# Will this change to a Trainium2 kernel pass its check?

The kernel runs 3 model parts in a row (qwen306, citri, f5) on the 8 cores of one Trainium2 chip. It is written with Tile and Bass and kept as a source tree under src/, which a build step joins into one file. The check builds it, runs it in the instruction-level simulator with the race detector on, and compares the outputs with a reference. The source before the change passes.

## The change

~~~diff
--- a/src/common/consts.py
+++ b/src/common/consts.py
@@ -39,13 +39,13 @@
         self.used[page] += n
         assert self.used[page] <= P, name
         return self.where[name]
-    def load_rows(self, s, sem, vectors, page):
+    def load_rows(self, s, sem, vectors, page, engine=None):
         mark = None
         for name, v in vectors.items():
             flat = v[:] if len(v.shape) == 1 else v[:, :].flatten()
             width = min(P, flat.shape[0])
             _, r, n = self.place(name, page, flat.shape[0] // width)
-            mark = s.dma(sem, self.rows[page][r : r + n, 0:width], flat.rearrange("(r f) -> r f", f=width))
+            mark = s.dma(sem, self.rows[page][r : r + n, 0:width], flat.rearrange("(r f) -> r f", f=width), engine)
         s.ends_at(mark, self.rows[page])
         return mark
     def turn_rows(self, s, page, bank, ready):
--- a/src/qwen306/plan.py
+++ b/src/qwen306/plan.py
@@ -2,7 +2,7 @@
 from src.qwen306.config import GROUPS
 TABLE = {
     **{f"xin{i}": (2048 * i, [P, 1024], BF16) for i in range(8)},
-    "xT": (16384, [P, 2, 8, 128], BF16),
+    "xT": (66048, [P, 4, 8, 128], BF16),
     "ropeA": (20480, [P, 8, 2, 128], BF16),
     "ropeB": (24576, [P, 8, 2, 128], BF16),
     "cos": (32768, [P, 8, 64], BF16),
--- a/src/qwen306/qkv.py
+++ b/src/qwen306/qkv.py
@@ -2,6 +2,16 @@
 from src.common.order import Section
 from src.qwen306.config import D, EPS, HEAD, KT, SCALE, TILES
 ALU, ACT = mybir.AluOpType, mybir.ActivationFunctionType
+def tables(k, s):
+    nc, q = k.nc, k.q
+    for kind in range(2):
+        wide = lambda e: q["gain"][:, 128 * kind + e : 128 * kind + e + 64].unsqueeze(1).to_broadcast([128, 8, 64])
+        for e in (0, 64):
+            nc.vector.tensor_tensor(out=q["ropeA"][:, :, kind, e : e + 64], in0=q["cos"][:], in1=wide(e), op=ALU.mult)
+        nc.vector.scalar_tensor_tensor(out=q["ropeB"][:, :, kind, 0:64], in0=q["sin"][:], scalar=-1.0, in1=wide(64), op0=ALU.mult, op1=ALU.mult)
+        m = s.dve(nc.vector.tensor_tensor(out=q["ropeB"][:, :, kind, 64:128], in0=q["sin"][:], in1=wide(0), op=ALU.mult))
+    s.ends_at(m, q["gain"], q["cos"], q["sin"])
+    return m
 def rope(k, s, i, r, ready, free):
     nc, q = k.nc, k.q
     qk, t1, t2, rop = (q[n][:, i % 2, :] for n in ("qk", "t1", "t2", "rop"))
@@ -29,7 +39,7 @@
         item, loaded = k.stream.use(s, "wqkv")
         w = item.t[:].rearrange("p (k n) -> p k n", k=8)
         pe_t, pe_q, pe_r, ev_t, ev_q, roped, ev_r, rstd = ([None] * 8 for _ in range(8))
-        for t in range(TILES + 2):
+        for t in range(TILES + 4):
             if t < TILES:
                 i = t
                 s.pe.need(ev_t[i - 2] if i > 1 else None)
@@ -37,20 +47,20 @@
                 for kk in range(KT):
                     m = nc.tensor.transpose(xt[:, 128 * kk : 128 * kk + 128], q[f"xin{i}"][:, 128 * kk : 128 * kk + 128], c.ident[:])
                 pe_t[i] = s.pe(m)
-                s.dve.need(pe_t[i], pe_q[i - 2] if i > 1 else None)
-                ev_t[i] = s.dve(nc.vector.tensor_copy(q["xT"][:, i % 2].rearrange("p k n -> p (k n)"), xt))
+                s.dve.need(pe_t[i], pe_q[i - 4] if i > 3 else None)
+                ev_t[i] = s.dve(nc.vector.tensor_copy(q["xT"][:, i % 4].rearrange("p k n -> p (k n)"), xt))
                 s.act.need(rstd[i - 1] if i else None)
                 a = s.act(nc.scalar.activation(q["junkx"][:], q[f"xin{i}"][:], ACT.Square, accum_out=ssx[:, i : i + 1]))
                 s.dve.need(a)
                 a = s.dve(nc.vector.tensor_scalar(out=ex[:, i : i + 1], in0=ssx[:, i : i + 1], scalar1=1.0 / D, scalar2=EPS, op0=ALU.mult, op1=ALU.add))
                 s.pool.need(a)
                 rstd[i] = s.pool(nc.gpsimd.tensor_tensor(out=rx[:, i : i + 1], in0=ex[:, i : i + 1], in1=c.minus_half[:], op=ALU.pow))
-            if 1 <= t <= TILES:
-                i = t - 1
+            if 3 <= t < TILES + 3:
+                i = t - 3
                 s.pe.need(ev_t[i], ev_q[i - 2] if i > 1 else None)
                 acc = ar.bank(2 + i % 2)
                 for kk in range(KT):
-                    m = nc.tensor.matmul(acc, q["xT"][:, i % 2, kk, :], w[:, kk, :], start=kk == 0, stop=kk == KT - 1)
+                    m = nc.tensor.matmul(acc, q["xT"][:, i % 4, kk, :], w[:, kk, :], start=kk == 0, stop=kk == KT - 1)
                 pe_q[i] = s.pe(m)
                 s.act.need(pe_q[i], *([roped[i - 2], ev_q[i - 2]] if i > 1 else []))
                 qk = q["qk"][:, i % 2, :]
@@ -65,10 +75,10 @@
                 m = s.dve(nc.vector.tensor_scalar(out=ssh[:, i, :], in0=ssh[:, i, :], scalar1=1.0 / HEAD, scalar2=eex[:, i : i + 1], op0=ALU.mult, op1=ALU.add))
                 s.pool.need(m)
                 m = s.pool(nc.gpsimd.tensor_tensor(out=ssh[:, i, :], in0=ssh[:, i, :], in1=c.minus_half[:].to_broadcast([128, 3]), op=ALU.pow))
-                s.dve.need(moved)
+                s.dve.need(moved, tables(k, s) if i == 0 else None)
                 roped[i] = rope(k, s, i, ssh[:, i, :], m, pe_r[i - 2] if i > 1 else None)
-            if t >= 2:
-                i = t - 2
+            if t >= 4:
+                i = t - 4
                 s.pe.need(roped[i], ev_r[i - 2] if i > 1 else None)
                 rt = ar.bank16(4 + i % 2)[:, 0:384]
                 for h in range(3):
--- a/src/qwen306/start.py
+++ b/src/qwen306/start.py
@@ -7,12 +7,13 @@
     load_x = lambda s, i: s.dma(k.loads[i], q[f"xin{i}"][:], x[128 * i : 128 * (i + 1), :])
     with Section(k, "qwen_start") as s:
         ident = c.build(s)
-        rows = c.load_rows(s, k.loads[8], {n: ins[f"qwen306_{n}"] for n in ("g_a", "g_qn", "g_kn", "g_m")}, 0)
+        rows = c.load_rows(s, k.loads[8], {n: ins[f"qwen306_{n}"] for n in ("g_a", "g_qn", "g_kn", "g_m")}, 0, nc.scalar)
         xin = [load_x(s, 0)]
         item = k.stream.pump(s, "wqkv", (nc.sync, nc.scalar, nc.scalar))
-        load = lambda sem, out, src: s.dma(k.loads[sem], out, src.rearrange("(i p) f -> p i f", p=128), nc.scalar)
+        xin += [load_x(s, i) for i in range(1, 4)]
+        load = lambda sem, out, src: s.dma(k.loads[sem], out, src.rearrange("(i p) f -> p i f", p=128))
         cs, sn = load(10, q["cos"][:], ins["qwen306_cos"]), load(11, q["sin"][:], ins["qwen306_sin"])
-        xin += [load_x(s, i) for i in range(1, 8)]
+        xin += [load_x(s, i) for i in range(4, 8)]
         for i in range(8):
             s.ends_at(xin[i], q[f"xin{i}"])
         cols = c.turn_rows(s, 0, 6, (ident, rows))
@@ -21,14 +22,9 @@
             m = nc.tensor.matmul(gain[:, 128 * j : 128 * j + 128], *reversed(c.bias_row(n, 0, 128)), start=True, stop=True)
         s.act.need(s.pe(m))
         g = s.act(nc.scalar.copy(q["gain"][:], gain))
-        s.dve.need(g, cs, sn)
-        for kind in range(2):
-            wide = lambda e: q["gain"][:, 128 * kind + e : 128 * kind + e + 64].unsqueeze(1).to_broadcast([128, 8, 64])
-            for e in (0, 64):
-                nc.vector.tensor_tensor(out=q["ropeA"][:, :, kind, e : e + 64], in0=q["cos"][:], in1=wide(e), op=ALU.mult)
-            nc.vector.scalar_tensor_tensor(out=q["ropeB"][:, :, kind, 0:64], in0=q["sin"][:], scalar=-1.0, in1=wide(64), op0=ALU.mult, op1=ALU.mult)
-            m = s.dve(nc.vector.tensor_tensor(out=q["ropeB"][:, :, kind, 64:128], in0=q["sin"][:], in1=wide(0), op=ALU.mult))
-        s.ends_at(m, q["gain"], q["cos"], q["sin"], q["ropeA"], q["ropeB"])
+        s.ends_at(g, q["gain"])
+        s.ends_at(cs, q["cos"])
+        s.ends_at(sn, q["sin"])
         w = item.t[:].rearrange("p (k n) -> p k n", k=8)
         s.dve.need(item.mark, cols)
         for kk in range(8):
~~~

## Review

The change moves xT to offset 66048 with four slots, moves the rope tables into the qkv section, and moves the start loads between queues. The first question is which files make up src/, so that the placement and section code can be found.

~~~text
$ wc -l src/*
    1 src/NAME
  206 src/build.py
   10 src/citri/config.py
   64 src/citri/gate.py
   37 src/citri/halo.py
  107 src/citri/mix.py
   49 src/citri/plan.py
   30 src/common/arena.py
   73 src/common/consts.py
   39 src/common/exchange.py
   14 src/common/kit.py
   24 src/common/norm.py
   45 src/common/order.py
   19 src/common/softmax.py
   44 src/common/stream.py
   90 src/f5/attention.py
    9 src/f5/config.py
   70 src/f5/mlp.py
   24 src/f5/norm.py
   51 src/f5/plan.py
   67 src/f5/setup.py
   12 src/main.py
   63 src/qwen306/attention.py
    9 src/qwen306/config.py
  110 src/qwen306/mlp.py
   54 src/qwen306/oproj.py
   53 src/qwen306/plan.py
   86 src/qwen306/qkv.py
   48 src/qwen306/start.py
   68 src/schedule.py
 1576 total
~~~

The listing showed src/common/order.py and arena.py as the likely homes of ordering and memory. This read asks which offsets and sizes src/qwen306/plan.py gives to the tiles near 66048, 16384, 20480 and 24576.

~~~text
$ cat -n src/qwen306/plan.py | sed -n '1,53p'
1	from src.common.arena import BF16, F32, P
2	from src.qwen306.config import GROUPS
3	TABLE = {
4	    **{f"xin{i}": (2048 * i, [P, 1024], BF16) for i in range(8)},
5	    "xT": (16384, [P, 2, 8, 128], BF16),
6	    "ropeA": (20480, [P, 8, 2, 128], BF16),
7	    "ropeB": (24576, [P, 8, 2, 128], BF16),
8	    "cos": (32768, [P, 8, 64], BF16),
9	    "sin": (33792, [P, 8, 64], BF16),
10	    "gain": (35840, [P, 256], BF16),
11	    "qk": (36864, [P, 2, 384], BF16),
12	    "t1": (38400, [P, 2, 384], BF16),
13	    "t2": (39936, [P, 2, 384], BF16),
14	    "rop": (41472, [P, 2, 384], BF16),
15	    "junkx": (43008, [P, 1024], BF16),
16	    "junk": (28672, [P, 2, 384], BF16),
17	    "stat": (45056, [P, 128], F32),
18	    "qkT": (45568, [P, 3, 1024], BF16),
19	    "V": (51712, [P, 8, 128], BF16),
20	    "prob": (0, [P, 2, 2, 1024], BF16),
21	    "probT": (8192, [P, 2, 2048], BF16),
22	    "mixS": (53760, [P, 2, 8, 2, 64], BF16),
23	    "mixA": (57856, [P, 2, 8, 2, 64], BF16),
24	    "xo": (61952, [P, 1024], BF16),
25	    "xoT": (64000, [P, 8, 128], BF16),
26	    "x2T": (0, [P, 8, 128], F32),
27	    "sqT": (16384, [P, 8, 128], BF16),
28	    "h2T": (18432, [P, 8, 128], BF16),
29	    "hidO": (20480, [P, 12, 128], BF16),
30	    "hidP": (23552, [P, 12, 128], BF16),
31	    "h2P": (8576, [P, 8, 128], BF16),
32	    "partS": (10624, [P, 8, 128], F32),
33	    "partR": (70144, [P, 8, 128], F32),
34	    "sil": (26624, [P, 2, 512], F32),
35	    "rb": (30720, [P, 128], F32),
36	    "y0T": (31232, [P, 8, 128], BF16),
37	    "y0n": (33280, [P, 1024], BF16),
38	    "y0all": (36864, [P, 8, 1024], BF16),
39	}
40	def loads(ins):
41	    def cut(a, b, k):
42	        return lambda t: t[:].rearrange("p (k n) -> p k n", k=k)[:, :, a:b]
43	    def rows(w):
44	        return w.rearrange("(k p) n -> p k n", p=P)
45	    out = [("wqkv", [(cut(0, 256, 8), rows(ins["qwen306_w_q"])), (cut(256, 384, 8), rows(ins["qwen306_w_k"])), (cut(384, 512, 8), rows(ins["qwen306_w_v"]))])]
46	    for j in range(4):
47	        out.append((f"wo{j}", [(cut(0, 1024, 4), rows(ins["qwen306_w_o"][512 * j : 512 * (j + 1), :]))]))
48	    for j in range(GROUPS):
49	        for w in ("gate", "up"):
50	            out.append((f"{w}{j}", [(cut(0, 512, 8), rows(ins[f"qwen306_w_{w}"][:, 512 * j : 512 * (j + 1)]))]))
51	    for j in range(GROUPS):
52	        out.append((f"down{j}", [(cut(0, 1024, 4), rows(ins["qwen306_w_down"][512 * j : 512 * (j + 1), :]))]))
53	    return out
~~~

plan.py puts xoT at 64000 with 2048 bytes, ending at 66048, and partR at 70144 with 4096 bytes, ending at 74240; the four-slot xT covers 66048 to 74240 and therefore overlaps partR. The question now is how order.py tracks waits, ends_at and the section boundary.

~~~text
$ cat -n src/common/order.py | sed -n '1,45p'
1	from typing import NamedTuple
2	class Mark(NamedTuple):
3	    lane: object
4	    n: int
5	class Lane:
6	    def __init__(self, engine, sem):
7	        self.engine, self.sem, self.n, self.seen = engine, sem, 0, {}
8	    def __call__(self, inst):
9	        inst.then_inc(self.sem, 1)
10	        self.n += 1
11	        return Mark(self, self.n)
12	    def need(self, *marks):
13	        for m in marks:
14	            if m is not None and self.seen.get(m.lane, 0) < m.n:
15	                self.engine.wait_ge(m.lane.sem, m.n)
16	                self.seen[m.lane] = m.n
17	class Section:
18	    def __init__(self, kit, name):
19	        self.kit, self.name, nc = kit, name, kit.nc
20	        self.pe = Lane(nc.tensor, kit.sems["pe"])
21	        self.act = Lane(nc.scalar, kit.sems["act"])
22	        self.dve = Lane(nc.vector, kit.sems["dve"])
23	        self.pool = Lane(nc.gpsimd, kit.sems["pool"])
24	        self.sp = Lane(nc.sync, kit.sems["sp"])
25	        self.dmas, self.ends, self.done = {}, {}, {}
26	    def __enter__(self):
27	        self.guard = self.kit.tc.tile_critical(name=self.name, done=self.done)
28	        self.guard.__enter__()
29	        return self
30	    def dma(self, sem, out, in_, engine=None):
31	        lane = self.dmas.setdefault(id(sem), Lane(None, sem))
32	        (engine or self.kit.nc.sync).dma_start(out=out, in_=in_).then_inc(sem, 16)
33	        lane.n += 16
34	        return Mark(lane, lane.n)
35	    def ends_at(self, mark, *tensors):
36	        for t in tensors:
37	            self.ends[id(t)] = (t, mark)
38	    def __exit__(self, *exc):
39	        if exc[0] is None:
40	            for t, mark in self.ends.values():
41	                self.done.setdefault((mark.lane.sem, mark.n), []).append(t[:])
42	            for lane in (self.pe, self.act, self.dve, self.pool, self.sp, *self.dmas.values()):
43	                if lane.n:
44	                    self.done.setdefault((lane.sem, lane.n), [])
45	        return self.guard.__exit__(*exc)
~~~

The overlap of xT with partR from 70144 to 74240 stands as the first hazard. The question for arena.py is how tiles of TABLE are placed in one SBUF buffer, whether overlap is tracked there, and how large the buffer is.

~~~text
$ cat -n src/common/arena.py | sed -n '1,30p'
1	from concourse import mybir
2	BF16, F32 = mybir.dt.bfloat16, mybir.dt.float32
3	P = 128
4	SLOT = 8192
5	SLOTS = 16
6	KEEP = SLOT * SLOTS
7	WORK = KEEP + 6144
8	TOTAL = 207 * 1024
9	class Arena:
10	    def __init__(self, nc, stack):
11	        self.nc = nc
12	        self.base = (nc.sbuf_base + 31) // 32 * 32
13	        stack.enter_context(nc.sbuf_tensor("arena", [P, TOTAL], mybir.dt.uint8))
14	        self.placed = {}
15	        self.ring = [self.at(f"ring{i}", [P, SLOT // 2], BF16, i * SLOT) for i in range(SLOTS)]
16	        self.psum = [nc.alloc_psum_tensor(f"pair{i}", [P, 1024], F32) for i in range(4)]
17	    def at(self, name, shape, dtype, offset):
18	        size = 4 if dtype == F32 else 2
19	        for n in shape[1:]:
20	            size *= n
21	        assert offset + size <= TOTAL, (name, offset, size)
22	        t = self.nc.alloc_sbuf_tensor_at(name, list(shape), dtype, offset=self.base + offset)
23	        self.placed[name] = t
24	        return t
25	    def plan(self, table, prefix):
26	        return {n: self.at(f"{prefix}_{n}", shape, dtype, WORK + off) for n, (off, shape, dtype) in table.items()}
27	    def bank(self, i):
28	        return self.psum[i // 2][:, (i % 2) * 512 : (i % 2 + 1) * 512]
29	    def bank16(self, i):
30	        return self.bank(i).bitcast(BF16)
~~~

arena.py gives WORK = 8192 * 16 + 6144 = 137216 and TOTAL = 211968, so xT ending at 137216 + 74240 = 211456 fits. order.py hands done marks to tile_critical. The question is what start.py leaves in flight and which marks end each tile.

~~~text
$ cat -n src/qwen306/start.py | sed -n '1,48p'
1	from concourse import mybir
2	from src.common.order import Section
3	ALU = mybir.AluOpType
4	def start(k):
5	    nc, ins, q, c = k.nc, k.ins, k.q, k.consts
6	    x = ins["qwen306_x"]
7	    load_x = lambda s, i: s.dma(k.loads[i], q[f"xin{i}"][:], x[128 * i : 128 * (i + 1), :])
8	    with Section(k, "qwen_start") as s:
9	        ident = c.build(s)
10	        rows = c.load_rows(s, k.loads[8], {n: ins[f"qwen306_{n}"] for n in ("g_a", "g_qn", "g_kn", "g_m")}, 0)
11	        xin = [load_x(s, 0)]
12	        item = k.stream.pump(s, "wqkv", (nc.sync, nc.scalar, nc.scalar))
13	        load = lambda sem, out, src: s.dma(k.loads[sem], out, src.rearrange("(i p) f -> p i f", p=128), nc.scalar)
14	        cs, sn = load(10, q["cos"][:], ins["qwen306_cos"]), load(11, q["sin"][:], ins["qwen306_sin"])
15	        xin += [load_x(s, i) for i in range(1, 8)]
16	        for i in range(8):
17	            s.ends_at(xin[i], q[f"xin{i}"])
18	        cols = c.turn_rows(s, 0, 6, (ident, rows))
19	        gain = k.arena.bank(7)[:, 0:256]
20	        for j, n in enumerate(("g_qn", "g_kn")):
21	            m = nc.tensor.matmul(gain[:, 128 * j : 128 * j + 128], *reversed(c.bias_row(n, 0, 128)), start=True, stop=True)
22	        s.act.need(s.pe(m))
23	        g = s.act(nc.scalar.copy(q["gain"][:], gain))
24	        s.dve.need(g, cs, sn)
25	        for kind in range(2):
26	            wide = lambda e: q["gain"][:, 128 * kind + e : 128 * kind + e + 64].unsqueeze(1).to_broadcast([128, 8, 64])
27	            for e in (0, 64):
28	                nc.vector.tensor_tensor(out=q["ropeA"][:, :, kind, e : e + 64], in0=q["cos"][:], in1=wide(e), op=ALU.mult)
29	            nc.vector.scalar_tensor_tensor(out=q["ropeB"][:, :, kind, 0:64], in0=q["sin"][:], scalar=-1.0, in1=wide(64), op0=ALU.mult, op1=ALU.mult)
30	            m = s.dve(nc.vector.tensor_tensor(out=q["ropeB"][:, :, kind, 64:128], in0=q["sin"][:], in1=wide(0), op=ALU.mult))
31	        s.ends_at(m, q["gain"], q["cos"], q["sin"], q["ropeA"], q["ropeB"])
32	        w = item.t[:].rearrange("p (k n) -> p k n", k=8)
33	        s.dve.need(item.mark, cols)
34	        for kk in range(8):
35	            scaled = s.dve(nc.vector.tensor_scalar(out=w[:, kk, :], in0=w[:, kk, :], scalar1=c.col("g_a", kk), scalar2=None, op0=ALU.mult))
36	        s.ends_at(scaled, item.t, k.arena.psum[3])
37	    k.stream.fill("wo3")
38	def turn_vectors(k):
39	    with Section(k, "turn_vectors") as s:
40	        for page in (1, 2):
41	            k.consts.turn_rows(s, page, 5 + page - 1, ())
42	def vectors(k):
43	    ins, c = k.ins, k.consts
44	    with Section(k, "vectors") as s:
45	        vec = lambda b, names: {f"{n}{b}": ins[f"citri_{n}{b}"] for n in names}
46	        c.load_rows(s, k.loads[12], {n: v for b in (0, 1) for n, v in vec(b, ("taps", "g_a", "b_a", "b_down", "b_ex", "ls")).items()}, 1)
47	        f5 = {f"f5_{n}": ins[f"f5_{n}"] for n in ("cond", "b_mod", "b_q", "b_k", "b_v", "b_o", "b_up", "b_down")}
48	        c.load_rows(s, k.loads[13], {**vec(0, ("b_up", "b_sq")), **vec(1, ("b_up", "b_sq")), **f5}, 2)
~~~

The hazards listed so far are xT over partR and the rope table reads of cos, sin and gain in a later section. The question is how qkv.py orders the reads and writes of xT, ropeA, ropeB, qk and the PSUM banks.

~~~text
$ cat -n src/qwen306/qkv.py | sed -n '1,80p'
1	from concourse import mybir
2	from src.common.order import Section
3	from src.qwen306.config import D, EPS, HEAD, KT, SCALE, TILES
4	ALU, ACT = mybir.AluOpType, mybir.ActivationFunctionType
5	def rope(k, s, i, r, ready, free):
6	    nc, q = k.nc, k.q
7	    qk, t1, t2, rop = (q[n][:, i % 2, :] for n in ("qk", "t1", "t2", "rop"))
8	    a, b = q["ropeA"][:, i], q["ropeB"][:, i]
9	    heads = lambda ap, c0, c1: ap.rearrange("p (h e) -> p h e", e=128)[:, :, c0:c1]
10	    for h0, h1, kind in ((0, 2, 0), (2, 3, 1)):
11	        cut = lambda ap, c0, c1: heads(ap, c0, c1)[:, h0:h1, :]
12	        wide = lambda ap, c0, c1: ap[:, kind : kind + 1, c0:c1].to_broadcast([128, h1 - h0, c1 - c0])
13	        nc.vector.tensor_tensor(out=cut(t1, 0, 128), in0=cut(qk, 0, 128), in1=wide(a, 0, 128), op=ALU.mult)
14	        nc.vector.tensor_tensor(out=cut(t2, 0, 64), in0=cut(qk, 64, 128), in1=wide(b, 0, 64), op=ALU.mult)
15	        m = s.dve(nc.vector.tensor_tensor(out=cut(t2, 64, 128), in0=cut(qk, 0, 64), in1=wide(b, 64, 128), op=ALU.mult))
16	    s.dve.need(m, free)
17	    m = s.dve(nc.vector.tensor_tensor(out=rop, in0=t1, in1=t2, op=ALU.add))
18	    s.dve.need(m, ready)
19	    for h in range(3):
20	        x = rop[:, 128 * h : 128 * h + 128]
21	        m = s.dve(nc.vector.tensor_scalar(out=x, in0=x, scalar1=r[:, h : h + 1], scalar2=SCALE if h == 2 else None, op0=ALU.mult, **({"op1": ALU.mult} if h == 2 else {})))
22	    return m
23	def qkv(k):
24	    nc, q, c, ar = k.nc, k.q, k.consts, k.arena
25	    st = q["stat"]
26	    ssx, ex, rx, eex = (st[:, 8 * i : 8 * i + 8] for i in range(4))
27	    ssh = st[:, 32:56].rearrange("p (i h) -> p i h", h=3)
28	    with Section(k, "qwen_qkv") as s:
29	        item, loaded = k.stream.use(s, "wqkv")
30	        w = item.t[:].rearrange("p (k n) -> p k n", k=8)
31	        pe_t, pe_q, pe_r, ev_t, ev_q, roped, ev_r, rstd = ([None] * 8 for _ in range(8))
32	        for t in range(TILES + 2):
33	            if t < TILES:
34	                i = t
35	                s.pe.need(ev_t[i - 2] if i > 1 else None)
36	                xt = ar.bank16(i % 2)
37	                for kk in range(KT):
38	                    m = nc.tensor.transpose(xt[:, 128 * kk : 128 * kk + 128], q[f"xin{i}"][:, 128 * kk : 128 * kk + 128], c.ident[:])
39	                pe_t[i] = s.pe(m)
40	                s.dve.need(pe_t[i], pe_q[i - 2] if i > 1 else None)
41	                ev_t[i] = s.dve(nc.vector.tensor_copy(q["xT"][:, i % 2].rearrange("p k n -> p (k n)"), xt))
42	                s.act.need(rstd[i - 1] if i else None)
43	                a = s.act(nc.scalar.activation(q["junkx"][:], q[f"xin{i}"][:], ACT.Square, accum_out=ssx[:, i : i + 1]))
44	                s.dve.need(a)
45	                a = s.dve(nc.vector.tensor_scalar(out=ex[:, i : i + 1], in0=ssx[:, i : i + 1], scalar1=1.0 / D, scalar2=EPS, op0=ALU.mult, op1=ALU.add))
46	                s.pool.need(a)
47	                rstd[i] = s.pool(nc.gpsimd.tensor_tensor(out=rx[:, i : i + 1], in0=ex[:, i : i + 1], in1=c.minus_half[:], op=ALU.pow))
48	            if 1 <= t <= TILES:
49	                i = t - 1
50	                s.pe.need(ev_t[i], ev_q[i - 2] if i > 1 else None)
51	                acc = ar.bank(2 + i % 2)
52	                for kk in range(KT):
53	                    m = nc.tensor.matmul(acc, q["xT"][:, i % 2, kk, :], w[:, kk, :], start=kk == 0, stop=kk == KT - 1)
54	                pe_q[i] = s.pe(m)
55	                s.act.need(pe_q[i], *([roped[i - 2], ev_q[i - 2]] if i > 1 else []))
56	                qk = q["qk"][:, i % 2, :]
57	                moved = s.act(nc.scalar.copy(qk, acc[:, 0:384]))
58	                for h in range(3):
59	                    sums = s.act(nc.scalar.activation(q["junk"][:, i % 2, 128 * h : 128 * h + 128], acc[:, 128 * h : 128 * h + 128], ACT.Square, accum_out=ssh[:, i, h : h + 1]))
60	                s.act.need(rstd[i])
61	                ev_q[i] = s.act(nc.scalar.activation(q["V"][:, i, :], acc[:, 384:512], ACT.Identity, scale=rx[:, i : i + 1]))
62	                s.dve.need(sums)
63	                ee = s.dve(nc.vector.tensor_scalar(out=eex[:, i : i + 1], in0=ex[:, i : i + 1], scalar1=EPS, scalar2=None, op0=ALU.mult))
64	                s.dve.need(ee)
65	                m = s.dve(nc.vector.tensor_scalar(out=ssh[:, i, :], in0=ssh[:, i, :], scalar1=1.0 / HEAD, scalar2=eex[:, i : i + 1], op0=ALU.mult, op1=ALU.add))
66	                s.pool.need(m)
67	                m = s.pool(nc.gpsimd.tensor_tensor(out=ssh[:, i, :], in0=ssh[:, i, :], in1=c.minus_half[:].to_broadcast([128, 3]), op=ALU.pow))
68	                s.dve.need(moved)
69	                roped[i] = rope(k, s, i, ssh[:, i, :], m, pe_r[i - 2] if i > 1 else None)
70	            if t >= 2:
71	                i = t - 2
72	                s.pe.need(roped[i], ev_r[i - 2] if i > 1 else None)
73	                rt = ar.bank16(4 + i % 2)[:, 0:384]
74	                for h in range(3):
75	                    m = nc.tensor.transpose(rt[:, 128 * h : 128 * h + 128], q["rop"][:, i % 2, 128 * h : 128 * h + 128], c.ident[:])
76	                pe_r[i] = s.pe(m)
77	                s.dve.need(pe_r[i])
78	                ev_r[i] = s.dve(nc.vector.tensor_copy(q["qkT"][:, :, 128 * i : 128 * i + 128], rt.rearrange("p (h n) -> p h n", h=3)))
79	        k.stream.free(s, "wqkv", pe_q[7])
80	        for i in range(TILES):
~~~

The order of sections and of the three layers is not yet shown by any printed line. The question for schedule.py is which sections run before and after the qwen start and qkv sections and how the plans share the work region.

~~~text
$ cat -n src/schedule.py | sed -n '1,68p'
1	from src.citri import gate as citri_gate
2	from src.citri import halo
3	from src.citri import plan as cplan
4	from src.citri.mix import mix
5	from src.common.exchange import exchange
6	from src.f5 import attention as f5_attention
7	from src.f5 import mlp as f5_mlp
8	from src.f5 import plan as fplan
9	from src.f5.setup import modulation
10	from src.qwen306 import mlp as qmlp
11	from src.qwen306 import plan as qplan
12	from src.qwen306.attention import attention
13	from src.qwen306.oproj import own_x
14	from src.qwen306.qkv import qkv
15	from src.qwen306.start import start, turn_vectors, vectors
16	def plans(k):
17	    k.q, k.t, k.f = k.arena.plan(qplan.TABLE, "q"), k.arena.plan(cplan.TABLE, "c"), k.arena.plan(fplan.TABLE, "f")
18	    for loads in (qplan.loads, cplan.loads, fplan.loads):
19	        k.stream.plan(loads(k.ins))
20	def run(k):
21	    plans(k)
22	    qwen(k)
23	    citri(k)
24	    f5(k)
25	def qwen(k):
26	    q = k.q
27	    start(k)
28	    qkv(k)
29	    own_x(k)
30	    k.stream.fill("cup02")
31	    vectors(k)
32	    halves = [tuple(q[n][:, h].rearrange("p r h t -> p r (h t)") for n in ("mixA", "mixS")) for h in range(2)]
33	    with exchange(k, q["mixA"][:]) as x:
34	        attention(k)
35	        x.all_to_all(halves, "R p S f -> S p R f")
36	    turn_vectors(k)
37	    qmlp.own_pass(k)
38	    k.stream.fill("cup10")
39	    qmlp.partner_pass(k)
40	    with exchange(k, k.t["eA"][:]) as x:
41	        qmlp.finish(k)
42	        halo.edges(k)
43	        halo.gather(k, x)
44	    qmlp.collect(k)
45	def citri(k):
46	    mix(k, 0)
47	    k.stream.fill("fwo0")
48	    citri_gate.gate(k, 0)
49	    qmlp.store(k)
50	    k.stream.fill("fdown0")
51	    mix(k, 1)
52	    modulation(k)
53	    citri_gate.gate(k, 1)
54	    k.stream.fill("fdown3")
55	def f5(k):
56	    f = k.f
57	    with exchange(k, f["hA"][:]) as x:
58	        f5_attention.enter(k)
59	        x.all_gather(f["hA"][:].rearrange("p r k t -> p r (k t)"), f["hS"][:].rearrange("p k t -> p (k t)"), "R p f -> S p R f")
60	    citri_gate.turn_out(k)
61	    with exchange(k, f["mA"][:]) as x:
62	        f5_attention.attention(k)
63	        x.all_to_all([(f["mA"][:], f["mS"][:])], "R p S t -> S p R t")
64	    citri_gate.store(k)
65	    with exchange(k, f["y2all"][:], stream="out") as x:
66	        f5_mlp.mlp(k)
67	        x.to_zero(f["y2all"][:], f["y2n"][:])
68	    f5_mlp.store(k)
~~~

start.py line 36 ends psum[3] at a DVE mark, and the change drops the DVE wait on g at line 24, so bank 7 read by ACT at line 23 may lose its end; schedule.py runs qkv right after start. The section's closing lines after line 80 of qkv.py decide the end marks of xT and the rope tables, and they were cut off at line 80. The question is which mark ends each of these tiles.

~~~text
$ cat -n src/qwen306/qkv.py | sed -n '78,86p'
78	                ev_r[i] = s.dve(nc.vector.tensor_copy(q["qkT"][:, :, 128 * i : 128 * i + 128], rt.rearrange("p (h n) -> p h n", h=3)))
79	        k.stream.free(s, "wqkv", pe_q[7])
80	        for i in range(TILES):
81	            s.ends_at(roped[i], q[f"xin{i}"])
82	        s.ends_at(pe_q[7], q["xT"], ar.psum[0])
83	        s.ends_at(roped[7], *(q[n] for n in ("qk", "ropeA", "ropeB", "t1", "t2", "junk", "junkx", "stat")), c.minus_half)
84	        s.ends_at(pe_r[7], q["rop"], c.ident)
85	        s.ends_at(ev_r[7], q["qkT"], ar.psum[2])
86	        s.ends_at(ev_q[7], q["V"], ar.psum[1])
~~~

qkv.py line 82 ends xT at pe_q[7] and line 83 ends ropeA and ropeB at roped[7]. The order of sections rests on tile_critical with its done argument, whose definition no printed line has shown; docs/ may explain the rules for done lists and in-order engines. The question is which doc lines describe tile_critical.

~~~text
$ grep -rnE 'tile_critical|done=' docs
(library or docs, not printed)
~~~

The docs grep pointed to docs/trainium-docs/programming-models/02-tile.md lines 118 to 160 for sections with done. The question is what an entry waits for and what a listed tensor's mark has to cover.

~~~text
$ cat -n docs/trainium-docs/programming-models/02-tile.md | sed -n '112,174p'
(library or docs, not printed)
~~~

By 02-tile.md lines 153-154, an instruction in a section with done= gets waits from Tile for earlier work on its tensors, and later code that depends on such a section's use of a listed tile waits for the listed value; at a section's edges this ordering also holds between tensors that alloc_sbuf_tensor_at placed on shared bytes under different names. By schedule.py lines 28 to 34, own_x (oproj.py), vectors (start.py) and attention (attention.py) follow qkv. The question for attention.py is which banks, engines and waits its first uses of pair 3 have.

~~~text
$ cat -n src/qwen306/attention.py | sed -n '1,63p'
1	from src.common.order import Section
2	from src.common.softmax import RowStats, exp_rows, normalize
3	from src.qwen306.config import A_TILES, B_TILES, TILES
4	def place_of(q, i):
5	    if i in A_TILES:
6	        j = 2 * (i - 3)
7	        return q["mixS"][:, 0, j : j + 2, :, :], 2
8	    j = 16 * B_TILES.index(i)
9	    return q["mixS"][:, 1, :, :, j : j + 16], 8
10	def attention(k):
11	    nc, q, c, ar = k.nc, k.q, k.consts, k.arena
12	    st = q["stat"]
13	    rows = RowStats(st[:, 64:128], 16)
14	    tiles = [*A_TILES, *B_TILES]
15	    with Section(k, "qwen_attention") as s:
16	        exp, norm, turned, back, mixed, out = {}, {}, {}, {}, {}, {}
17	        for t in range(TILES + 2):
18	            if t < TILES:
19	                i = tiles[t]
20	                n = i + 1
21	                for h in range(2):
22	                    u = 2 * t + h
23	                    pair = ar.psum[h]
24	                    s.pe.need(exp.get(u - 2))
25	                    for c0 in range(0, n * 128, 512):
26	                        c1 = min(c0 + 512, n * 128)
27	                        last = c1 == n * 128
28	                        m = nc.tensor.matmul(pair[:, c0:c1], q["qkT"][:, h, 128 * i : 128 * i + 128], q["qkT"][:, 2, c0:c1], start=True, stop=not last)
29	                    m = s.pe(nc.tensor.matmul(pair[:, 128 * i : n * 128], c.ident[:], c.mask[:], start=False, stop=True))
30	                    p = q["prob"][:, t % 2, h, 0 : n * 128]
31	                    exp[u] = exp_rows(k, s, rows, u, pair[:, 0 : n * 128], p, m, turned.get(t - 2))
32	            if 1 <= t <= TILES:
33	                i = tiles[t - 1]
34	                norm[t - 1] = normalize(k, s, rows, 2 * t - 2, [q["prob"][:, (t - 1) % 2, h, 0 : (i + 1) * 128] for h in range(2)], [exp[2 * t - 2], exp[2 * t - 1]])
35	                s.pe.need(norm[t - 1])
36	                for b in range(0, i + 1, 4):
37	                    kts = range(b, min(b + 4, i + 1))
38	                    bank = ar.bank16(4 + b // 4)
39	                    s.pe.need(back.get((t - 2, b)), back.get((t - 3, b)))
40	                    for kt in kts:
41	                        for h in range(2):
42	                            m = nc.tensor.transpose(bank[:, 256 * (kt - b) + 128 * h : 256 * (kt - b) + 128 * h + 128], q["prob"][:, (t - 1) % 2, h, 128 * kt : 128 * kt + 128], c.ident[:])
43	                    turned[t - 1] = s.pe(m)
44	                    on_dve = b == 0 and t % 2 == 0
45	                    mover = s.dve if on_dve else s.act
46	                    mover.need(turned[t - 1], mixed.get(t - 3))
47	                    dst, src = q["probT"][:, (t - 1) % 2, 256 * b : 256 * (kts[-1] + 1)], bank[:, 0 : 256 * len(kts)]
48	                    back[t - 1, b] = mover(nc.vector.tensor_copy(dst, src) if on_dve else nc.scalar.copy(dst, src))
49	            if t >= 2:
50	                i = tiles[t - 2]
51	                s.pe.need(back[t - 2, 0], back.get((t - 2, 4)), out.get(t - 4))
52	                acc = ar.bank(6 + t % 2)[:, 0:256]
53	                for kt in range(i + 1):
54	                    m = nc.tensor.matmul(acc, q["V"][:, kt, :], q["probT"][:, t % 2, 256 * kt : 256 * kt + 256], start=kt == 0, stop=kt == i)
55	                mixed[t - 2] = s.pe(m)
56	                s.act.need(mixed[t - 2])
57	                dst, ns = place_of(q, i)
58	                out[t - 2] = s.act(nc.scalar.copy(dst, acc.rearrange("p (h s t) -> p s h t", h=2, s=ns)))
59	        s.ends_at(turned[7], q["prob"], q["qkT"], c.ident, c.mask)
60	        s.ends_at(mixed[7], q["probT"], q["V"], ar.psum[2])
61	        s.ends_at(norm[7], st)
62	        s.ends_at(exp[15], ar.psum[0], ar.psum[1])
63	        s.ends_at(out[7], q["mixS"], ar.psum[3])
~~~

attention.py line 52 selects bank 6 or 7, and the matmul at line 54 is a later write of it. The overlap of xT with partR remains; the question for mlp.py, which schedule.py imports as qmlp, is what precedes the exchange of partR and when partR is written and read.

~~~text
$ cat -n src/qwen306/mlp.py | sed -n '46,110p'
46	        if m8 % 4 == 3:
47	            last = s.pe(m)
48	            each(m8 // 4, last)
49	    return last
50	def own_pass(k):
51	    nc, q, ar = k.nc, k.q, k.arena
52	    with exchange(k, q["h2P"][:]) as x:
53	        with Section(k, "qwen_own") as s:
54	            h = oproj(k, s)
55	            s.ends_at(h[-1], ar.psum[2])
56	            last, prod = gate_up(k, s, q["h2T"], q["hidO"], h, False)
57	            s.ends_at(last, q["h2T"])
58	            s.ends_at(prod[-1], q["hidO"])
59	            blank_edges(k, s)
60	        x.to_partner(q["h2P"][:], q["h2T"][:])
61	def partner_pass(k):
62	    nc, q, ar = k.nc, k.q, k.arena
63	    with exchange(k, q["partR"][:]) as x:
64	        with Section(k, "qwen_partner") as s:
65	            last, prod = gate_up(k, s, q["h2P"], q["hidP"], [None] * KT, True)
66	            s.ends_at(last, q["h2P"])
67	            out = []
68	            def keep(b, mark):
69	                s.act.need(mark)
70	                out.append(s.act(nc.scalar.copy(flat(q["partS"][:, 4 * b : 4 * b + 4, :]), ar.bank(4 + b))))
71	            last = down(k, s, q["hidP"], prod, 2, keep)
72	            s.ends_at(last, q["hidP"], *(k.stream.items[f"down{j}"].t for j in range(GROUPS)))
73	            s.ends_at(out[-1], q["partS"], ar.psum[2])
74	        x.to_partner(q["partR"][:], q["partS"][:])
75	def finish(k):
76	    nc, q, c, ar = k.nc, k.q, k.consts, k.arena
77	    with Section(k, "qwen_down") as s:
78	        half = []
79	        def add_x(b, mark):
80	            s.dve.need(mark)
81	            part = flat(q["x2T"][:, 4 * b : 4 * b + 4, :])
82	            half.append(s.dve(nc.vector.tensor_tensor(out=part, in0=ar.bank(6 + b), in1=part, op=ALU.add)))
83	        last = down(k, s, q["hidO"], [None] * GROUPS, 3, add_x)
84	        for j in range(GROUPS):
85	            k.stream.free(s, f"down{j}", last)
86	        s.ends_at(last, q["hidO"])
87	        s.ends_at(half[-1], q["x2T"], ar.psum[3])
88	    with Section(k, "qwen_out") as s:
89	        y = [s.dve(nc.vector.tensor_tensor(out=flat(q["y0T"][:, b : b + 2, :]), in0=flat(q["x2T"][:, b : b + 2, :]), in1=flat(q["partR"][:, b : b + 2, :]), op=ALU.add)) for b in range(0, KT, 2)]
90	        for kk in range(KT):
91	            s.pe.need(y[kk // 2])
92	            m = nc.tensor.transpose(ar.bank16(0)[:, 128 * kk : 128 * kk + 128], q["y0T"][:, kk, :], c.ident[:])
93	        turned = s.pe(m)
94	        s.act.need(turned)
95	        out = s.act(nc.scalar.copy(q["y0n"][:], ar.bank16(0)))
96	        s.ends_at(y[-1], q["x2T"], q["partR"])
97	        s.ends_at(turned, q["y0T"], c.ident)
98	        s.ends_at(out, q["y0n"], ar.psum[0])
99	def collect(k):
100	    with exchange(k, k.q["y0all"][:], stream="out") as x:
101	        x.to_zero(k.q["y0all"][:], k.q["y0n"][:])
102	def store(k):
103	    nc, q, out = k.nc, k.q, k.outs[0]
104	    with k.tc.If(nc.sync.partition_id() == 0):
105	        for r0, all8 in ((0, q["y0n"][:].unsqueeze(1)), (1, q["y0all"][:, 1:8])):
106	            r1 = r0 + all8.shape[1]
107	            nc.sync.dma_start(out=out[384 + 64 * r0 : 384 + 64 * r1, :].rearrange("(r t) d -> t r d", t=64), in_=all8[0:64])
108	            for j, tile in enumerate((7, 0, 1, 2)):
109	                rows = out[128 * tile + 16 * r0 : 128 * tile + 16 * r1, :]
110	                nc.sync.dma_start(out=rows.rearrange("(r t) d -> t r d", t=16), in_=all8[64 + 16 * j : 80 + 16 * j])
~~~

What the ready signal for partR waits for was not read, so that point rests on the chain through mixA. The remaining question is whether the check agrees that the changed kernel passes.

## Verdict

1. Altered: xT gets four slots at 66048, matmuls trail by three steps, tables moves to qkv, loads change queues.
2. xT slots: tile i overwrites slot i % 4 after pe_q[i-4], issued at step i-1. rope i waits for pe_r[i-2], issued one step earlier; transposes wait for roped[i] of the previous step. No cycle; all eight tiles run in both ranges.
3. Memory: xT ends at 66048 + 8192 = 74240; 137216 + 74240 = 211456, below 211968. It covers partR. By 02-tile.md lines 153-154 Tile orders such aliases (placed by alloc_sbuf_tensor_at under different names) at the edges of sections, and qkv.py line 82 ends xT at pe_q[7]. A peer's partR send follows the mixA exchange in schedule.py; the ready signal itself was not read.
4. Tables: gain, cos and sin carry their own marks, so Tile adds the waits in qkv; need(m) precedes rope.
5. Weightiest: psum[3] ends at scaled, and DVE no longer waits for g in start, so ACT's read of bank 7 is uncovered. Tables on DVE waits for g through gain; ev_r[7] follows on DVE; attention's PE reads qkT (line 28) before writing banks 6 and 7 (line 54). Ordered.
6. Semaphores: the row mark counts all four loads. Likely passes.

Forecast: passes.

## The check

~~~text
tile_stack_qwen306_citri_f5.py: 28 modules, 1405 lines
Relative error of output 0 in the simulator: 2.983e-03
Relative error of output 1 in the simulator: 3.465e-03
Relative error of output 2 in the simulator: 4.287e-03
1 passed
~~~

## What the pass rests on

The check passed, with output errors of 2.983e-03, 3.465e-03 and 4.287e-03, which agrees with the answer but does not show why. The question is whether the fourth xT slot is what keeps the copy of tile i off the slot that the trailing matmul of tile i-3 still has to read.

The matmuls now trail the transposes by three steps, so at step t the code issues DVE's copy of tile t into xT ahead of PE's matmuls of tile t-3. Four slots put these tiles in different slots. With index i % 3, tiles t and t-3 share a slot. PE's transposes of tile t precede both, but nothing orders DVE's copy against PE's matmuls that follow; the kept wait on pe_q[i-4] covers only an older tile. The race detector should report the copy of tile 3 against the matmul of tile 0.

~~~diff
--- a/src/qwen306/qkv.py
+++ b/src/qwen306/qkv.py
@@ -48,7 +48,7 @@
                     m = nc.tensor.transpose(xt[:, 128 * kk : 128 * kk + 128], q[f"xin{i}"][:, 128 * kk : 128 * kk + 128], c.ident[:])
                 pe_t[i] = s.pe(m)
                 s.dve.need(pe_t[i], pe_q[i - 4] if i > 3 else None)
-                ev_t[i] = s.dve(nc.vector.tensor_copy(q["xT"][:, i % 4].rearrange("p k n -> p (k n)"), xt))
+                ev_t[i] = s.dve(nc.vector.tensor_copy(q["xT"][:, i % 3].rearrange("p k n -> p (k n)"), xt))
                 s.act.need(rstd[i - 1] if i else None)
                 a = s.act(nc.scalar.activation(q["junkx"][:], q[f"xin{i}"][:], ACT.Square, accum_out=ssx[:, i : i + 1]))
                 s.dve.need(a)
@@ -60,7 +60,7 @@
                 s.pe.need(ev_t[i], ev_q[i - 2] if i > 1 else None)
                 acc = ar.bank(2 + i % 2)
                 for kk in range(KT):
-                    m = nc.tensor.matmul(acc, q["xT"][:, i % 4, kk, :], w[:, kk, :], start=kk == 0, stop=kk == KT - 1)
+                    m = nc.tensor.matmul(acc, q["xT"][:, i % 3, kk, :], w[:, kk, :], start=kk == 0, stop=kk == KT - 1)
                 pe_q[i] = s.pe(m)
                 s.act.need(pe_q[i], *([roped[i - 2], ev_q[i - 2]] if i > 1 else []))
                 qk = q["qk"][:, i % 2, :]
~~~

Likely a data race: the build should succeed, and the simulator's race detector should raise a RaceCondition on the xT tile between DVE's tensor_copy and PE's matmul in the qwen_qkv section.

~~~text
tile_stack_qwen306_citri_f5.py: 28 modules, 1405 lines
E   concourse.bass_interp.WorkerRaceCondition: Worker process crashed during simulation: 1 (exit code 1), 2 (exit code 1), 3 (exit code 1), 4 (exit code 1), 5 (exit code 1), 6 (exit code 1), 7 (exit code 1), 8 (exit code 1)
E   Worker 1 raised bass_rust.RaceCondition: Single-core race (core 0)
E   WRITE(timed_kernel/q_xT_132) without proper synchronization with prior op READ(timed_kernel/q_xT_132) which is PE instruction #36, but this WRITE is only synchronized with PE instructions through #35.
E   Prior Instruction I-382 :  PE Matmult wait:S[lane_dve]>=17 out=[dt.float32@pair1_set:[[1024, 128], [1, 512]]] in=[dt.bfloat16@timed_kernel/ring0_94_set:[[4096, 128], [1, 512]], dt.bfloat16@timed_kernel/q_xT_132_set:[[4096, 128], [1, 128]]] start_tensor_calc=True stop_tensor_calc=False tile_size=(128, 128) tile_position=(0, 0)  layer=timed_kernel
E   Current Instruction I-375 : DVE TensorCopy wait:S[lane_pe]>=6 out=[dt.bfloat16@timed_kernel/q_xT_132_set:[[4096, 128], [1, 1024]]] in=[dt.bfloat16@pair0_set+1024:[[2048, 128], [1, 1024]]]  update:S[lane_dve]++1 layer=timed_kernel
E   Prior READ AP: PhysicalAccessPattern(ap=[[4096, 128], [1, 128]], offset=0, dtype=dt.bfloat16, dynamic_ap_info=None, memref='timed_kernel/q_xT_132', memsetref='timed_kernel/q_xT_132_set', shape_register=None, bass_ap=None)
E   Current WRITE AP: PhysicalAccessPattern(ap=[[4096, 128], [1, 1024]], offset=0, dtype=dt.bfloat16, dynamic_ap_info=None, memref='timed_kernel/q_xT_132', memsetref='timed_kernel/q_xT_132_set', shape_register=None, bass_ap=None)
E   Shadow view of prior READ:118
E   Shadow view of current WRITE:93
E   Prior Instruction Traceback:
E     File "test_sim_stack_qwen306_citri_f5.py", line 1161, in test_tile_stack_qwen306_citri_f5
E       _rtest()
E     File "test_sim_stack_qwen306_citri_f5.py", line 867, in test_tile_stack_qwen306_citri_f5
E       _ret = tile_stack_qwen306_citri_f5_kernel(tc, ins, outs)
E     File "src/main.py:12, in tile_stack_qwen306_citri_f5_kernel
E       schedule__run(common_kit__Kit(tc, ins, outs, stack))
E     File "src/schedule.py:22, in schedule__run
E       schedule__qwen(k)
E     File "src/schedule.py:28, in schedule__qwen
E       qwen306_qkv__qkv(k)
E     File "src/qwen306/qkv.py:63, in qwen306_qkv__qkv
E       m = nc.tensor.matmul(acc, q["xT"][:, i % 3, kk, :], w[:, kk, :], start=kk == 0, stop=kk == qwen306_config__KT - 1)
E   Current Instruction Traceback:
E     File "test_sim_stack_qwen306_citri_f5.py", line 1161, in test_tile_stack_qwen306_citri_f5
E       _rtest()
E     File "test_sim_stack_qwen306_citri_f5.py", line 867, in test_tile_stack_qwen306_citri_f5
E       _ret = tile_stack_qwen306_citri_f5_kernel(tc, ins, outs)
E     File "src/main.py:12, in tile_stack_qwen306_citri_f5_kernel
E       schedule__run(common_kit__Kit(tc, ins, outs, stack))
E     File "src/schedule.py:22, in schedule__run
E       schedule__qwen(k)
E     File "src/schedule.py:28, in schedule__qwen
E       qwen306_qkv__qkv(k)
E     File "src/qwen306/qkv.py:51, in qwen306_qkv__qkv
E       ev_t[i] = s.dve(nc.vector.tensor_copy(q["xT"][:, i % 3].rearrange("p k n -> p (k n)"), xt))
E   caused by RuntimeError: in instruction I-375: OpDebugInfo(OpDebugInfoData { op_name: None, tensorizer_id: None, filename: Some("tile_stack_qwen306_citri_f5.py"), lineno: Some(714), bass_funcname: Some("qwen306_qkv__qkv"), kernel_name: Some("test_tile_stack_qwen306_citri_f5:timed_kernel"), 
E   (The other workers' errors are in this exception's `raised`, and on stderr.)
1 failed
~~~

## Why

In the changed src/qwen306/qkv.py, step t issues DVE's copy of tile t into xT ahead of PE's matmuls of tile t-3, and no wait orders the two. With four slots those tiles lie in different slots, and the copy reuses the slot of tile t-4 after waiting for pe_q[t-4]; this version passed. With index i % 3 and that wait kept, the detector raised RaceCondition on q_xT: DVE's TensorCopy was synchronized with PE only through instruction #35, while the matmul reading the tile was #36. The runs do not isolate the moved rope tables, the end marks, the moved loads, or xT's overlap with partR. In these versions, copies that waited for the matmuls of their slot's previous tile held (two slots at lag one, four at lag three); three slots at lag three, with the wait one tile older, raced.

Read before the verdict: src/qwen306/plan.py:1-53, src/common/order.py:1-45, src/common/arena.py:1-30, src/qwen306/start.py:1-48, src/qwen306/qkv.py:1-80, src/schedule.py:1-68, src/qwen306/qkv.py:78-86, docs/trainium-docs/programming-models/02-tile.md:112-174, src/qwen306/attention.py:1-63, src/qwen306/mlp.py:46-110.
